# Will this change to a Trainium2 kernel pass its check?

The kernel runs 3 model parts in a row (sdxl, openelm, qwen317) on the 8 cores of one Trainium2 chip. It is written with Tile and Bass and kept as a source tree under src/, which a build step joins into one file. The check builds it, runs it in the instruction-level simulator with the race detector on, and compares the outputs with a reference. The source before the change passes.

## The change

~~~diff
--- a/src/common/arena.py
+++ b/src/common/arena.py
@@ -14,6 +14,18 @@
         self.bytes = -(-size // 32) * 32
     def meets(self, other):
         return self.first <= other.last and other.first <= self.last
+class Use:
+    def __init__(self, name, buffer, shape, first, last, at=0):
+        self.name, self.buffer, self.shape, self.first, self.last, self.at, self.size = name, buffer, shape, first, last, at, 1
+        for n in shape:
+            self.size *= n
+    def view(self, tile):
+        dims = "abcd"[: len(self.shape)]
+        sizes = dict(zip(dims, self.shape))
+        return tile[:, self.at : self.at + self.size].rearrange(f"p ({' '.join(dims)}) -> p {' '.join(dims)}", **sizes)
+    def meets(self, other):
+        apart = self.at >= other.at + other.size or other.at >= self.at + self.size
+        return self.buffer == other.buffer and not apart and self.first <= other.last and other.first <= self.last
 WEIGHTS = [(1, 1), (1, 0.5), (0.5, 0.5), (2, 1), (1, 2), (0, 1), (1, 0), (0.25, 0.5), (0.5, 1)]
 def pack(regions, capacity=SBUF_BYTES):
     for n, (a, b) in enumerate(WEIGHTS):
@@ -37,11 +49,14 @@
         placed.append(r)
     return {r.name: r for r in regions}
 class Arena:
-    def __init__(self, sbuf, psum, regions):
+    def __init__(self, sbuf, psum, regions, uses):
         self.sbuf, self.psum, self.regions, self.now, self.serial = sbuf, psum, pack(regions), 0, 0
-        self.banks, self.turn = {}, {}
+        self.banks, self.turn, self.uses = {}, {}, {u.name: u for u in uses}
+        for u in uses:
+            for other in uses:
+                assert u is other or not u.meets(other), f"{u.name} and {other.name} meet in {u.buffer}"
     def check(self, name):
-        r = self.regions[name]
+        r = self.uses[name] if name in self.uses else self.regions[name]
         assert r.first <= self.now <= r.last, f"{name} is planned for {ORDER[r.first]} to {ORDER[r.last]}, not {ORDER[self.now]}"
     def tile(self, name):
         r = self.regions[name]
--- a/src/common/core.py
+++ b/src/common/core.py
@@ -12,9 +12,15 @@
         self.tiles = {}
     def tile(self, name):
         self.arena.check(name)
+        use = self.arena.uses.get(name)
+        if use:
+            return use.view(self.tile(use.buffer))
         if name not in self.tiles:
             self.tiles[name] = self.arena.tile(name)
         return self.tiles[name]
+    def whole(self, name):
+        self.arena.check(name)
+        return self.tile(self.arena.uses[name].buffer if name in self.arena.uses else name)
     def bank(self, group, shape, dtype=F32):
         return self.arena.bank(group, shape, dtype)
     def find_index(self):
--- a/src/common/exchange.py
+++ b/src/common/exchange.py
@@ -2,12 +2,14 @@
 from concourse.replica_groups import get_cc_xor_peer_info
 from src.common.core import CORES
 GROUPS = [list(range(CORES))]
+PIECES = {"s_op_all": 2, "s_part_all1": 2, "s_part_all0": 2, "q_part_all": 2}
 class Exchange:
     def __init__(self, k):
         self.k, self.block, self.cc, self.sems, self.flying, self.sent, self.arrivals = k, None, None, {}, [], {}, []
-    def open(self, names, sends):
-        self.close()
-        tiles = [self.k.tile(n) for n in names if ":" not in n]
+    def open(self, sends):
+        uses = self.k.arena.uses.values()
+        names = [f"{u.name}:{n}" if n else u.name for u in uses for n in range(PIECES.get(u.name, 1))]
+        tiles = [self.k.tile(n) for n in dict.fromkeys(u.buffer for u in uses)]
         self.block = self.k.tc.collective(replica_groups=GROUPS, shared_outs=[t[:] for t in tiles], sems=len(names) + sends)
         self.cc = self.block.__enter__()
         self.sems, self.local = dict(zip(names, self.cc.sems)), list(self.cc.sems[len(names) :])
@@ -20,10 +22,9 @@
         waits, self.arrivals = self.arrivals, []
         return [self.sent.get(local, arrival) for local, arrival in waits], [arrival for _, arrival in waits]
     def close(self):
-        if self.block is not None:
-            self.settle()
-            self.block.__exit__(None, None, None)
-            self.block = None
+        self.settle()
+        assert not self.local, f"{len(self.local)} sends less than planned"
+        self.block.__exit__(None, None, None)
     def _broadcast(self, name, src, dst, critical, **form):
         dst, local = self.k.tile(name)[:] if dst is None else dst, self.local.pop()
         inc = self.cc.remote_dma_broadcast_einops(dst, src, remote_sem=self.sems[name], local_sem=local, **form)
--- a/src/openelm/attn.py
+++ b/src/openelm/attn.py
@@ -54,6 +54,5 @@
         hT = k.tile(f"o_h2T{half}")
         k.copy("va"[half], hT[:].rearrange("p (m j) q -> p m j q", m=3), src[:, :, :, half, :])
         k.exchange.gather(f"o_h2T_all{half}", hT[:].rearrange("p n q -> p (n q)"), "R p c -> S p R c", critical=half == 0)
-    k.exchange.settle()
     nc.scalar.copy(k.tile("o_x1")[:], out[:])
 
--- a/src/openelm/ffn.py
+++ b/src/openelm/ffn.py
@@ -12,7 +12,7 @@
     return first, ([part[:, j, :] for j in range(4)], lambda mt: hid[:, mt, :], down, 4, cfg.PIECE)
 def critical(k, half, banks):
     first, second = parts(k, half)
-    reads = [k.tile(n) for n in (f"o_h2T_all{half}", f"o_hid{half}", *(f"o_w{n}{j}" for n in ("gate", "up", "down") for j in range(2)))]
+    reads = [k.whole(n) for n in (f"o_h2T_all{half}", f"o_hid{half}", *(f"o_w{n}{j}" for n in ("gate", "up", "down") for j in range(2)))]
     pipeline.mlp(k, banks, reads, first[0], first[7], [(first, [(k.tile(f"o_part{half}"), second)])])
     send_parts(k, half)
 def background(k, half, banks):
--- a/src/openelm/plan.py
+++ b/src/openelm/plan.py
@@ -1,5 +1,5 @@
 from src.common.core import BF16, F32
-from src.sdxl.plan import region
+from src.sdxl.plan import region, use
 SMALL = [
     region("o_cs_in", [64], BF16, "start", "s_oproj"),
     region("o_cs32", [64], F32, "s_ckv", "s_oproj"),
@@ -16,7 +16,8 @@
     *[region(f"o_wq{n}", [2, 3, 768], BF16, "s_ln3", "o_qkv", "s_ffn1") for n in range(2)],
     region("o_wkv", [2, 4, 3, 192], BF16, "s_ln3", "o_qkv", "s_ffn1"),
     *[region(f"o_wo{n}", [2, 1536], BF16, ("s_ln3", "s_red1")[n // 2], "o_wo", ("s_ffn1", "s_red1")[n // 2]) for n in range(3)],
-    *[region(f"o_w{n}{c}", [2, 3, 448], BF16, "s_red1", "q_ffn", load) for n, load in (("gate", None), ("up", "o_attn")) for c in range(2)],
+    *[region(f"o_wgate{c}", [2, 3, 448], BF16, "s_red1", "q_ffn") for c in range(2)],
+    *[region(f"o_wup{c}", [2, 3, 448], BF16, "o_kv", "q_ffn", "o_attn") for c in range(2)],
     *[region(f"o_wdown{n}", [2, 1536], BF16, "o_in", "q_ffn", ("o_attn", "o_ffn0")[n]) for n in range(2)],
 ]
 WORK = [
@@ -30,7 +31,6 @@
     region("o_qkv", [5, 64], BF16, "o_qkv", "o_kv"),
     region("o_QT", [12, 32], BF16, "o_kv", "o_attn"),
     region("o_kvT", [128], BF16, "o_kv", "o_wo"),
-    region("o_kvT_all", [8, 96], BF16, "s_oproj", "o_attn"),
     region("o_V", [2, 3, 65], BF16, "o_in", "o_attn"),
     region("o_vT", [3, 256], BF16, "o_attn", "o_attn"),
     *[region(f"o_p{n}", [256], BF16, "o_attn", "o_attn") for n in range(3)],
@@ -41,16 +41,21 @@
     region("o_h2", [384], BF16, "o_wo", "o_wo"),
     *[region(f"o_h2T{half}", [12, 16], BF16, "o_wo", "o_red0") for half in range(2)],
     region("o_x1", [384], F32, "o_wo", "q_ffn"),
-    *[region(f"o_h2T_all{half}", [8, 192], BF16, "s_oproj", ("o_ffn0", "q_ffn")[half]) for half in range(2)],
     *[region(f"o_act{n}", [128], BF16, "o_ffn0", "q_ffn") for n in range(4)],
     region("o_hid0", [4, 128], BF16, "o_ffn0", "o_ffn0"),
     region("o_hid1", [4, 128], BF16, "o_ffn0", "q_ffn"),
     region("o_part0", [4, 384], BF16, "o_ffn0", "o_red0"),
     region("o_part1", [4, 384], BF16, "o_ffn0", "q_out"),
-    *[region(f"o_part_all{h}", [8, 384], BF16, "o_ffn0", "q_ffn") for h in range(2)],
     region("o_y0", [384], BF16, "o_red0", "q_out"),
     region("o_y1", [384], BF16, "q_ffn", "end"),
-    *[region(f"o_y_all{h}", [8, 384], BF16, "o_ffn0", "end") for h in range(2)],
 ]
 REGIONS = SMALL + WEIGHTS + WORK
+USES = [
+    use("o_kvT_all", "x_d", [8, 96], "s_red1", "o_attn"),
+    *[use(f"o_h2T_all{half}", "x_e", [8, 192], "s_red1", ("o_ffn0", "q_in")[half], 1536 * half) for half in range(2)],
+    use("o_part_all0", "x_a", [8, 384], "o_in", "o_red0"),
+    use("o_part_all1", "x_d", [8, 384], "o_wo", "q_ffn"),
+    use("o_y_all0", "x_b", [8, 384], "q_in", "end"),
+    use("o_y_all1", "x_e", [8, 384], "q_ffn", "end"),
+]
 
--- a/src/qwen317/ffn.py
+++ b/src/qwen317/ffn.py
@@ -10,7 +10,7 @@
     hT, hid = k.tile("q_hT_all"), k.tile("q_hid")
     rhs = lambda n: hT[:, :, 16 * n : 16 * n + 16]
     acts = [k.tile(f"q_act{n}") for n in range(6)]
-    reads = [hT, hid, *(k.tile(f"q_w{n}{j}") for n in ("gate", "up", "down") for j in range(6))]
+    reads = [k.whole("q_hT_all"), hid, *(k.tile(f"q_w{n}{j}") for n in ("gate", "up", "down") for j in range(6))]
     first = (hid, P, cfg.KT, rhs, lambda i, n, cols: weight(k, i, n, cols), cfg.MTS, ACT.Silu, acts)
     parts = []
     for n in range(2):
--- a/src/qwen317/plan.py
+++ b/src/qwen317/plan.py
@@ -1,5 +1,5 @@
 from src.common.core import BF16, F32
-from src.sdxl.plan import region
+from src.sdxl.plan import region, use
 START = {"gate": ["o_attn"] + ["o_ffn0"] * 5, "up": ["o_ffn0"] * 3 + ["q_in"] * 3}
 LOAD = {("gate", j): ["o_ffn0", "q_in", "q_ffn"][j // 2] for j in range(6)} | {("up", j): "q_ffn" for j in range(6)}
 REGIONS = [
@@ -11,13 +11,15 @@
     region("q_rms_sq", [384], BF16, "q_in", "q_in"),
     region("q_h", [384], BF16, "q_in", "q_in"),
     region("q_hT", [16, 16], BF16, "q_in", "q_ffn"),
-    region("q_hT_all", [8, 256], BF16, "o_ffn0", "q_ffn"),
     region("q_place", [4, 128], BF16, "s_ckv", "q_ffn"),
     *[region(f"q_act{n}", [128], BF16, "q_ffn", "q_ffn") for n in range(6)],
     region("q_hid", [6, 128], BF16, "q_ffn", "q_ffn"),
     *[region(f"q_part{n}", [2, 512], BF16, "q_ffn", "end") for n in range(2)],
-    region("q_part_all", [8, 256], BF16, "q_in", "q_out"),
     region("q_y", [256], BF16, "q_out", "end"),
-    region("q_y_all", [8, 256], BF16, "o_ffn0", "end"),
+]
+USES = [
+    use("q_hT_all", "x_c", [8, 256], "o_ffn0", "q_ffn"),
+    use("q_part_all", "x_a", [8, 256], "q_in", "q_out"),
+    use("q_y_all", "x_c", [8, 256], "q_out", "end"),
 ]
 
--- a/src/schedule.py
+++ b/src/schedule.py
@@ -18,7 +18,7 @@
 from src.qwen317 import plan as q_plan
 from src.sdxl import ckv, crossattn, ffn, ln1, load, oproj, qkv, selfattn
 from src.sdxl import config as cfg
-from src.sdxl.plan import REGIONS
+from src.sdxl.plan import REGIONS, USES
 LOADS = [
     "s_wk", "s_wv", "s_wq", "s_mem", "s_wckv", "s_wo",
     *[f"s_w{n}{j}{part}" for n in ("cq", "co") for part in range(2) for j in range(2)],
@@ -26,7 +26,6 @@
     "o_wq0", "o_wq1", "o_wkv", "o_wo0", "o_wo1", "o_wo2", *[f"o_w{n}{c}" for n in ("gate", "up", "down") for c in range(2)],
     *[f"q_wgate{j}" for j in range(6)], *[f"q_wup{j}" for j in range(6)], *[f"q_wdown{m}" for m in range(6)],
 ]
-LAST = ["o_y_all0", "o_y_all1", "q_y_all"]
 def at(k, stage):
     k.arena.now = AT[stage]
     k.stream.pump()
@@ -40,7 +39,7 @@
     consts.early(k, cfg.EPS)
     qkv.prepare(k)
     load.pad(k)
-    k.exchange.open(["s_kv_peer", "s_op_all", "s_op_all:1", "s_ckv_all"], sends=4)
+    k.exchange.open(sends=19)
     consts.moves(k)
     consts.sums(k)
     small = vectors.load(k) + load.own_rows(k)
@@ -67,8 +66,7 @@
     warm(k, 8)
     resume(k, "s_oproj")
     oproj.self_out(k, x1)
-    h3T, h2T = ["s_h3T_all10", "s_h3T_all11", "s_h3T_all0"], ["o_h2T_all0", "o_h2T_all1"]
-    k.exchange.open([*h3T, "s_part_all1", "s_part_all1:1", "o_kvT_all", *h2T, "s_y_all1", "s_part_all0", "s_part_all0:1"], sends=10)
+    k.exchange.settle()
     at(k, "s_cq")
     crossattn.queries(k)
     at(k, "s_cattn")
@@ -105,12 +103,13 @@
     at(k, "o_wo")
     o_attn.project(k)
     k.filler.drain()
+    k.nc.gpsimd.memset(k.tile("s_y_all0")[0:1, 0, 0:1], 0.0)
     ffn.send_parts(k, 0)
+    k.exchange.settle(2)
     warm(k, 14)
     resume(k, "o_ffn0")
-    k.exchange.open(["o_part_all0", "q_hT_all", "o_part_all1", "s_y_all0"], sends=3)
     o_ffn.critical(k, 0, "mm")
-    k.exchange.settle()
+    k.exchange.settle(3)
     k.stream.gate(k.exchange.gates())
     ffn.reduce(k, 0, ffn.begin(k, 0, "wide"))
     ffn.send_out(k, 0)
@@ -125,7 +124,6 @@
     k.stream.gate(k.exchange.gates())
     k.filler.drain()
     o_ffn.send_parts(k, 1)
-    k.exchange.open(["q_part_all", "q_part_all:1", *LAST], sends=2)
 def qwen(k):
     at(k, "q_ffn")
     k.arena.set_banks(tr=(0, 1), mm=(2, 3, 6, 7), bg=(4, 5), wide=(0, 1), warm=(4,))
@@ -147,7 +145,7 @@
 def run_all(tc, ins, outs):
     k = Core(tc, ins, outs)
     with tc.sbuf_pool(name="arena", bufs=1) as sbuf, tc.psum_pool(name="banks", bufs=1) as psum, tc.manual_schedule():
-        k.arena = Arena(sbuf, psum, REGIONS + o_plan.REGIONS + q_plan.REGIONS)
+        k.arena = Arena(sbuf, psum, REGIONS + o_plan.REGIONS + q_plan.REGIONS, USES + o_plan.USES + q_plan.USES)
         loads = {**load.weights(k), **o_load.weights(k), **q_load.weights(k)}
         k.stream = Stream(k, [(name, loads[name]) for name in LOADS])
         k.exchange, k.filler, k.sems = Exchange(k), Filler(), Sems(k)
--- a/src/sdxl/ffn.py
+++ b/src/sdxl/ffn.py
@@ -33,9 +33,9 @@
     rhs = lambda c, mt: k.tile(f"s_wdown{mt // 3}")[:, mt % 3, c * 320 : (c + 1) * 320]
     return [part[:, j, :] for j in range(4)], lhs, rhs, cfg.HT, cfg.QUARTER
 def critical(k, banks):
-    names = ["s_h3T_all10", "s_h3T_all11", "s_hid1", *(f"s_w{n}{j}" for n in ("gate", "up", "down") for j in range(2))]
+    names = ["s_h3T_all10", "s_hid1", *(f"s_w{n}{j}" for n in ("gate", "up", "down") for j in range(2))]
     steps = [(hidden(k, 1, half), [(k.tile(f"s_part1{half}"), down(k, 1, half))]) for half in range(2)]
-    pipeline.mlp(k, banks, [k.tile(n) for n in names], k.tile("s_hid1"), [k.tile(f"s_act{n}") for n in range(5)], steps)
+    pipeline.mlp(k, banks, [k.whole(n) for n in dict.fromkeys(names)], k.tile("s_hid1"), [k.tile(f"s_act{n}") for n in range(5)], steps)
     send_parts(k, 1)
     k.exchange.settle()
 def send_parts(k, par):
--- a/src/sdxl/plan.py
+++ b/src/sdxl/plan.py
@@ -1,8 +1,10 @@
-from src.common.arena import Region
+from src.common.arena import Region, Use
 from src.common.core import BF16, F32, P
 from src.common.stages import AT
 def region(name, shape, dtype, first, last, load=None):
     return Region(name, [P, *shape], dtype, AT[first], AT[last], load and AT[load])
+def use(name, buffer, shape, first, last, at=0):
+    return Use(name, buffer, shape, AT[first], AT[last], at)
 CONSTANTS = [
     region("ident", [128], BF16, "start", "end"),
     region("zeros", [512], BF16, "start", "end"),
@@ -45,7 +47,6 @@
     region("s_hT", [10, 256], BF16, "s_ln1", "s_qkv"),
     region("s_QT", [3, 256], BF16, "s_qkv", "s_attn"),
     region("s_kv", [1418], BF16, "start", "s_attn"),
-    region("s_kv_peer", [1418], BF16, "start", "s_attn"),
     *[region(f"s_P{n}", [512], BF16, "s_attn", "s_attn") for n in range(4)],
     *[region(f"s_PT{n}", [4, 128], BF16, "s_attn", "s_attn") for n in range(4)],
     region("s_nmax", [10], F32, "s_attn", "s_attn"),
@@ -53,11 +54,9 @@
     region("s_mix", [2, 320], BF16, "s_attn", "s_attn"),
     *[region(f"s_mixT{par}", [3, 128], BF16, "s_attn", "s_attn") for par in range(2)],
     *[region(f"s_op{par}", [4, 320], BF16, "s_attn", "s_oproj") for par in range(2)],
-    region("s_op_all", [8, 320], BF16, "start", "s_oproj"),
     region("s_own_rows", [2, 2, 128], BF16, "start", "s_oproj"),
     region("s_memT", [16, 128], BF16, "s_attn", "s_ckv"),
     region("s_ckv", [2, 160], BF16, "s_ckv", "s_cq"),
-    region("s_ckv_all", [8, 2, 160], BF16, "start", "s_cattn"),
     *[region(f"s_c{n}", [1280], BF16, "s_cq", "s_cq") for n in "kv"],
     region("s_kcT", [10, 128], BF16, "s_cq", "s_cattn"),
     region("s_Vc", [20, 65], BF16, "s_cq", "s_cattn"),
@@ -78,19 +77,25 @@
     region("s_ln3_small", [32], F32, "s_ln3", "s_ln3"),
     region("s_h3", [640], BF16, "s_ln3", "s_ln3"),
     *[region(f"s_h3T{n}", [10, 32 if n == "0" else 16], BF16, "s_ln3", "s_red1") for n in ("10", "11", "0")],
-    *[region(f"s_h3T_all1{half}", [8, 160], BF16, "s_oproj", "s_ffn1") for half in range(2)],
-    region("s_h3T_all0", [8, 320], BF16, "s_oproj", "o_wo"),
     *[region(f"s_act{n}", [256], BF16, "s_ffn1", "o_wo") for n in range(5)],
     region("s_hid1", [5, 256], BF16, "s_ffn1", "s_ffn1"),
     region("s_hid0", [5, 256], BF16, "s_red1", "o_wo"),
     *[region(f"s_part1{half}", [4, 320], BF16, "s_ffn1", "o_qkv") for half in range(2)],
-    region("s_part_all1", [8, 320], BF16, "s_oproj", "s_red1"),
     *[region(f"s_part0{half}", [4, 320], BF16, "s_red1", "q_in") for half in range(2)],
-    region("s_part_all0", [8, 320], BF16, "s_oproj", "o_red0"),
     region("s_y1", [320], BF16, "s_red1", "o_red0"),
-    region("s_y_all1", [8, 320], BF16, "s_oproj", "o_wo"),
     region("s_y0", [320], BF16, "o_ffn0", "q_ffn"),
-    region("s_y_all0", [8, 320], BF16, "o_ffn0", "end"),
 ]
-REGIONS = CONSTANTS + SMALL + WEIGHTS + WORK
+BUFFERS = [region(name, [n], BF16, "start", "end") for name, n in (("x_a", 3072), ("x_b", 3072), ("x_c", 2560), ("x_d", 3072), ("x_e", 3072), ("x_f", 2560))]
+REGIONS = CONSTANTS + SMALL + WEIGHTS + WORK + BUFFERS
+USES = [
+    use("s_kv_peer", "x_f", [1418], "start", "s_attn"),
+    use("s_op_all", "x_a", [8, 320], "start", "s_oproj"),
+    use("s_ckv_all", "x_b", [8, 2, 160], "start", "s_cattn"),
+    *[use(f"s_h3T_all1{half}", "x_d", [8, 160], "s_oproj", "s_ffn1", 1280 * half) for half in range(2)],
+    use("s_h3T_all0", "x_c", [8, 320], "s_oproj", "o_wo"),
+    use("s_part_all1", "x_a", [8, 320], "s_cq", "s_red1"),
+    use("s_part_all0", "x_b", [8, 320], "s_co", "o_red0"),
+    use("s_y_all1", "x_f", [8, 320], "s_oproj", "o_attn"),
+    use("s_y_all0", "x_f", [8, 320], "o_wo", "end"),
+]
 
~~~

## Review

The change replaces several collective blocks by one opened at the start, and lets received tensors share six buffers x_a to x_f by stage. This first look is to find how Exchange opens, sends, settles and closes: which semaphores and waits does src/common/exchange.py use?

~~~text
$ cat -n src/common/exchange.py | sed -n '1,80p'
1	from concourse import mybir
2	from concourse.replica_groups import get_cc_xor_peer_info
3	from src.common.core import CORES
4	GROUPS = [list(range(CORES))]
5	class Exchange:
6	    def __init__(self, k):
7	        self.k, self.block, self.cc, self.sems, self.flying, self.sent, self.arrivals = k, None, None, {}, [], {}, []
8	    def open(self, names, sends):
9	        self.close()
10	        tiles = [self.k.tile(n) for n in names if ":" not in n]
11	        self.block = self.k.tc.collective(replica_groups=GROUPS, shared_outs=[t[:] for t in tiles], sems=len(names) + sends)
12	        self.cc = self.block.__enter__()
13	        self.sems, self.local = dict(zip(names, self.cc.sems)), list(self.cc.sems[len(names) :])
14	    def settle(self, count=None):
15	        now, self.flying = (self.flying, []) if count is None else (self.flying[:count], self.flying[count:])
16	        for name, local, inc, src in now:
17	            assert self.k.arena.regions[name].last >= self.k.arena.now, f"{name} is gone, its packets may not be"
18	            self.sent[local] = self.cc.wait_inc(local, inc, acquire_for_writing=[src], block_collective=True)
19	    def gates(self):
20	        waits, self.arrivals = self.arrivals, []
21	        return [self.sent.get(local, arrival) for local, arrival in waits], [arrival for _, arrival in waits]
22	    def close(self):
23	        if self.block is not None:
24	            self.settle()
25	            self.block.__exit__(None, None, None)
26	            self.block = None
27	    def _broadcast(self, name, src, dst, critical, **form):
28	        dst, local = self.k.tile(name)[:] if dst is None else dst, self.local.pop()
29	        inc = self.cc.remote_dma_broadcast_einops(dst, src, remote_sem=self.sems[name], local_sem=local, **form)
30	        self._announce(name, inc, local, self.k.nc.gpsimd.remote_dma_broadcast_local_sem_inc, src, dst, critical)
31	    def _announce(self, name, inc, local, local_inc, src, dst, critical=True):
32	        source = next(n for n, t in self.k.tiles.items() if t.tensor.name == src.tensor.name)
33	        self.flying.append((source, local, local_inc, src))
34	        arrival = self.cc.wait_inc(self.sems[name], inc, acquire=[dst])
35	        if critical:
36	            self.arrivals.append((local, arrival))
37	    def gather(self, name, src, pattern, dst=None, critical=True):
38	        self._broadcast(name, src, dst, critical, repeat=pattern)
39	    def scatter(self, name, src, pattern, dst=None, critical=True):
40	        self._broadcast(name, src, dst, critical, rearrange=pattern)
41	    def swap(self, name, src):
42	        dst, sem, local = self.k.tile(name)[:], self.sems[name], self.local.pop()
43	        for arm in self.k.tc.SwitchCoreId([mybir.EngineType.Pool], n=128):
44	            peer = get_cc_xor_peer_info(arm.logical, 1)
45	            engines = bin(peer.peer_dma_mask).count("1")
46	            self.cc.remote_dma(dst, src, remote_sem=sem, local_sem=local, pid=peer.peer_pid, routing_id=peer.peer_routing_id, dma_engine_mask=peer.peer_dma_mask)
47	        self._announce(name, engines, local, engines, src, dst)
48	    def to_first(self, name, src):
49	        dst, sem = self.k.tile(name)[0 : src.shape[0]], self.sems[name]
50	        for arm in self.k.tc.SwitchCoreId([mybir.EngineType.Pool], n=128):
51	            rank = arm.logical % CORES
52	            if rank:
53	                peer = get_cc_xor_peer_info(arm.logical, rank)
54	                self.cc.remote_dma(dst[:, rank, :], src, remote_sem=sem, pid=peer.peer_pid, routing_id=peer.peer_routing_id, dma_engine_mask=peer.peer_dma_mask)
55	            else:
56	                peers = [get_cc_xor_peer_info(arm.logical + r, r) for r in range(1, CORES)]
57	                self.k.nc.gpsimd.tensor_copy(dst[:, 0, :], src)
58	                self.cc.wait_inc(sem, sum(bin(p.peer_dma_mask).count("1") for p in peers), acquire=[dst])
~~~

In which order does src/schedule.py run the stages, and where are the blocks opened before the change?

~~~text
$ cat -n src/schedule.py | sed -n '1,80p'
1	from src.common import consts, vectors
2	from src.common.arena import Arena
3	from src.common.core import Core
4	from src.common.exchange import Exchange
5	from src.common.order import Filler, warm
6	from src.common.pipeline import Sems
7	from src.common.stages import AT
8	from src.common.stream import Stream
9	from src.openelm import attn as o_attn
10	from src.openelm import ffn as o_ffn
11	from src.openelm import inputs as o_inputs
12	from src.openelm import load as o_load
13	from src.openelm import plan as o_plan
14	from src.openelm import qkv as o_qkv
15	from src.qwen317 import ffn as q_ffn
16	from src.qwen317 import inputs as q_inputs
17	from src.qwen317 import load as q_load
18	from src.qwen317 import plan as q_plan
19	from src.sdxl import ckv, crossattn, ffn, ln1, load, oproj, qkv, selfattn
20	from src.sdxl import config as cfg
21	from src.sdxl.plan import REGIONS
22	LOADS = [
23	    "s_wk", "s_wv", "s_wq", "s_mem", "s_wckv", "s_wo",
24	    *[f"s_w{n}{j}{part}" for n in ("cq", "co") for part in range(2) for j in range(2)],
25	    *[f"s_w{n}{j}" for n in ("gate", "up", "down") for j in range(2)],
26	    "o_wq0", "o_wq1", "o_wkv", "o_wo0", "o_wo1", "o_wo2", *[f"o_w{n}{c}" for n in ("gate", "up", "down") for c in range(2)],
27	    *[f"q_wgate{j}" for j in range(6)], *[f"q_wup{j}" for j in range(6)], *[f"q_wdown{m}" for m in range(6)],
28	]
29	LAST = ["o_y_all0", "o_y_all1", "q_y_all"]
30	def at(k, stage):
31	    k.arena.now = AT[stage]
32	    k.stream.pump()
33	def resume(k, stage):
34	    k.stream.gate(k.exchange.gates())
35	    at(k, stage)
36	def sdxl(k):
37	    load.columns(k)
38	    k.find_index()
39	    load.x_tiles(k)
40	    consts.early(k, cfg.EPS)
41	    qkv.prepare(k)
42	    load.pad(k)
43	    k.exchange.open(["s_kv_peer", "s_op_all", "s_op_all:1", "s_ckv_all"], sends=4)
44	    consts.moves(k)
45	    consts.sums(k)
46	    small = vectors.load(k) + load.own_rows(k)
47	    k.later = o_load.rope_inputs(k) + o_load.mask_inputs(k) + o_load.gains(k)
48	    k.nc.gpsimd.tensor_copy(k.tile("s_cols32")[:], k.tile("s_cols")[:])
49	    k.stream.pump(until="s_wq")
50	    k.stream.small = small
51	    k.arena.set_banks(tr=(0, 1, 6, 7), warm=(5,))
52	    at(k, "s_ln1")
53	    k.stream.flush()
54	    warm(k, 16)
55	    ln1.run(k)
56	    at(k, "s_qkv")
57	    k.arena.set_banks(tr=(0, 1), mm=(2, 3, 4, 5), acc=(6, 7), stat=(7,), row=(2, 3, 4, 5), wide_row=(2, 4), warm=(6,))
58	    qkv.run(k)
59	    at(k, "s_attn")
60	    selfattn.attend(k)
61	    k.arena.now = AT["s_ckv"]
62	    ckv.project(k)
63	    x1 = oproj.begin(k)
64	    o_load.rope(k)
65	    o_load.mask(k)
66	    q_inputs.place(k)
67	    warm(k, 8)
68	    resume(k, "s_oproj")
69	    oproj.self_out(k, x1)
70	    h3T, h2T = ["s_h3T_all10", "s_h3T_all11", "s_h3T_all0"], ["o_h2T_all0", "o_h2T_all1"]
71	    k.exchange.open([*h3T, "s_part_all1", "s_part_all1:1", "o_kvT_all", *h2T, "s_y_all1", "s_part_all0", "s_part_all0:1"], sends=10)
72	    at(k, "s_cq")
73	    crossattn.queries(k)
74	    at(k, "s_cattn")
75	    crossattn.attend(k)
76	    at(k, "s_co")
77	    oproj.cross_out(k)
78	    at(k, "s_ln3")
79	    ffn.norm_and_gather(k)
80	    resume(k, "s_ffn1")
~~~

The second half of src/schedule.py holds the later stages that the change edits: which sends, settles and reductions follow the stage o_wo, and in which order?

~~~text
$ cat -n src/schedule.py | sed -n '81,160p'
81	    k.arena.set_banks(tr=(0, 1), mm=(4, 5, 2, 3), wide=(6,), stat=(7,), warm=(7,))
82	    y1 = ffn.begin(k, 1, "wide")
83	    warm(k, 12)
84	    ffn.critical(k, "mm")
85	    resume(k, "s_red1")
86	    k.arena.set_banks(tr=(0, 1), mm=(2, 3, 6), bg=(4, 5), wide=(6, 3), acc=(7,), stat=(7,), warm=(7,))
87	    k.filler.add(ffn.background(k, 0, "bg"))
88	    k.filler.take(4)
89	    warm(k, 2)
90	    ffn.reduce(k, 1, y1)
91	def openelm(k):
92	    k.arena.now = AT["o_in"]
93	    o_load.pad(k)
94	    k.stream.pump()
95	    k.nc.gpsimd.memset(k.tile("o_V")[:, :, :, 64:65], 1.0)
96	    o_inputs.run(k)
97	    at(k, "o_qkv")
98	    o_qkv.run(k)
99	    at(k, "o_kv")
100	    o_qkv.share_kv(k)
101	    ffn.send_out(k, 1)
102	    resume(k, "o_attn")
103	    ffn.store(k, 1)
104	    o_attn.attend(k)
105	    at(k, "o_wo")
106	    o_attn.project(k)
107	    k.filler.drain()
108	    ffn.send_parts(k, 0)
109	    warm(k, 14)
110	    resume(k, "o_ffn0")
111	    k.exchange.open(["o_part_all0", "q_hT_all", "o_part_all1", "s_y_all0"], sends=3)
112	    o_ffn.critical(k, 0, "mm")
113	    k.exchange.settle()
114	    k.stream.gate(k.exchange.gates())
115	    ffn.reduce(k, 0, ffn.begin(k, 0, "wide"))
116	    ffn.send_out(k, 0)
117	    k.filler.add(o_ffn.background(k, 1, "bg"))
118	    k.filler.take(3)
119	    y1 = o_ffn.begin(k, 0, "wide")
120	    at(k, "o_red0")
121	    o_ffn.total(k, 0, y1)
122	    at(k, "q_in")
123	    q_inputs.run(k, y1)
124	    k.exchange.settle()
125	    k.stream.gate(k.exchange.gates())
126	    k.filler.drain()
127	    o_ffn.send_parts(k, 1)
128	    k.exchange.open(["q_part_all", "q_part_all:1", *LAST], sends=2)
129	def qwen(k):
130	    at(k, "q_ffn")
131	    k.arena.set_banks(tr=(0, 1), mm=(2, 3, 6, 7), bg=(4, 5), wide=(0, 1), warm=(4,))
132	    q_ffn.run(k)
133	    sent = k.exchange.cc.last_trigger
134	    k.exchange.to_first("o_y_all0", k.tile("o_y0")[0:64])
135	    y2 = q_ffn.begin(k)
136	    y1 = o_ffn.begin(k, 1, "bg")
137	    o_ffn.total(k, 1, y1)
138	    k.nc.vector.tensor_copy(k.tile("o_y1")[0:64], y1)
139	    warm(k, 12)
140	    k.exchange.to_first("o_y_all1", k.tile("o_y1")[0:64])
141	    ffn.store(k, 0, "sa", behind=sent)
142	    o_ffn.store(k, 0, "sa")
143	    o_ffn.store(k, 1, "a")
144	    at(k, "q_out")
145	    q_ffn.finish(k, y2)
146	    q_ffn.store(k)
147	def run_all(tc, ins, outs):
148	    k = Core(tc, ins, outs)
149	    with tc.sbuf_pool(name="arena", bufs=1) as sbuf, tc.psum_pool(name="banks", bufs=1) as psum, tc.manual_schedule():
150	        k.arena = Arena(sbuf, psum, REGIONS + o_plan.REGIONS + q_plan.REGIONS)
151	        loads = {**load.weights(k), **o_load.weights(k), **q_load.weights(k)}
152	        k.stream = Stream(k, [(name, loads[name]) for name in LOADS])
153	        k.exchange, k.filler, k.sems = Exchange(k), Filler(), Sems(k)
154	        sdxl(k)
155	        openelm(k)
156	        qwen(k)
157	        k.exchange.close()
~~~

The old close settles and exits the block before the next open. This look is to find where the collective block, wait_inc, block_collective and last_trigger are defined: which library files hold them?

~~~text
$ grep -rnE 'block_collective|shared_outs|last_trigger|def wait_inc|acquire_for_writing' lib/concourse
(library or docs, not printed)
~~~

The grep pointed to lib/concourse/tile.py from line 607 on for the collective block and its waits. This look is to find what the block's entry and exit order across cores, and what a wait with acquire or with block_collective orders.

~~~text
$ cat -n lib/concourse/tile.py | sed -n '596,675p'
(library or docs, not printed)
~~~

The feed-forward of SDXL sends h3T, partial sums and outputs. This look is to find the order of sends, settles and readers in src/sdxl/ffn.py, and which engine reads s_part_all and s_y_all.

~~~text
$ cat -n src/sdxl/ffn.py | sed -n '1,66p'
1	from src.common import mlp, pipeline
2	from src.common.core import ACT, P
3	from src.common.linear import chain
4	from src.common.norms import layer_norm_pair
5	from src.common.order import warm
6	from src.common.rows import halves, strides, turned
7	from src.common.vectors import bias_row, column
8	from src.sdxl import config as cfg
9	def norm_and_gather(k):
10	    x2, h3 = k.tile("s_x2"), k.tile("s_h3")
11	    layer_norm_pair(k, halves(h3), halves(x2), cfg.EPS, "s_ln3", lambda: warm(k, 3), lambda: warm(k, 6))
12	    turn = turned(k, strides(h3, 5))[:].rearrange("p m (j h r q) -> p (m j) h r q", j=2, h=2, r=2)
13	    tmp = k.tile("s_ln3_t")
14	    view = lambda ap: ap.rearrange("p k (h q) -> p k h q", q=16)
15	    for name, halves_of in (("10", slice(0, 1)), ("11", slice(1, 2)), ("0", slice(0, 2))):
16	        own, par, n = k.tile(f"s_h3T{name}"), int(name[0]), 16 * (halves_of.stop - halves_of.start)
17	        gain, bias = (column(k, f"sdxl_{v}_m", "vectors5").unsqueeze(2).to_broadcast([P, 10, n]) for v in "gb")
18	        k.nc.vector.tensor_mul(view(tmp[:, :, 0:n]), turn[:, :, halves_of, par, :], view(gain))
19	        k.nc.vector.tensor_add(own[:], tmp[:, :, 0:n], bias)
20	        k.exchange.gather(f"s_h3T_all{name}", own[:].rearrange("p k n -> p (k n)"), "R p c -> S p R c", critical=par == 1)
21	    k.exchange.settle()
22	def hidden(k, par, half=None):
23	    hT = k.tile("s_h3T_all0" if half is None else f"s_h3T_all1{half}")
24	    lo, tokens = (0, 256) if half is None else (128 * half, 128)
25	    own = lambda t: t[..., lo : lo + tokens]
26	    rhs = lambda n: hT[:, :, 16 * n : 16 * n + 16] if half is not None else hT[:, :, n * 32 : (n + 1) * 32].rearrange("p r (h q) -> p h r q", h=2)
27	    weight = lambda i, n, cols: k.tile(f"s_w{('gate', 'up')[i]}{n % 2}")[:, n // 2, cols]
28	    acts, bias = [own(k.tile(f"s_act{n}")) for n in range(5)], tuple(column(k, f"sdxl_b_{n}") for n in ("gate", "up"))
29	    return k.tile(f"s_hid{par}")[:, :, lo : lo + tokens], tokens, cfg.KT, rhs, weight, range(0, cfg.HID, P), ACT.Gelu_apprx_tanh, acts, bias
30	def down(k, par, half):
31	    hid, part = k.tile(f"s_hid{par}"), k.tile(f"s_part{par}{half}")
32	    lhs = lambda mt: hid[:, mt, half * P : (half + 1) * P]
33	    rhs = lambda c, mt: k.tile(f"s_wdown{mt // 3}")[:, mt % 3, c * 320 : (c + 1) * 320]
34	    return [part[:, j, :] for j in range(4)], lhs, rhs, cfg.HT, cfg.QUARTER
35	def critical(k, banks):
36	    names = ["s_h3T_all10", "s_h3T_all11", "s_hid1", *(f"s_w{n}{j}" for n in ("gate", "up", "down") for j in range(2))]
37	    steps = [(hidden(k, 1, half), [(k.tile(f"s_part1{half}"), down(k, 1, half))]) for half in range(2)]
38	    pipeline.mlp(k, banks, [k.tile(n) for n in names], k.tile("s_hid1"), [k.tile(f"s_act{n}") for n in range(5)], steps)
39	    send_parts(k, 1)
40	    k.exchange.settle()
41	def send_parts(k, par):
42	    for half, name in enumerate((f"s_part_all{par}", f"s_part_all{par}:1")):
43	        dst = k.tile(f"s_part_all{par}")[64 * half : 64 * half + 64, :, :]
44	        k.exchange.scatter(name, k.tile(f"s_part{par}{half}")[:], "R (S q) j c -> S (j q) R c", dst=dst, critical=par == 1)
45	def begin(k, par, group):
46	    ps, x2, row = k.bank(group, [P, cfg.QUARTER]), k.tile("s_x2"), bias_row(k, "sdxl_b_down")
47	    for jj in range(2):
48	        k.nc.tensor.matmul(ps[:], k.spread[:, 2 * par + jj, :], x2[:, jj * 320 : (jj + 1) * 320], start=jj == 0, stop=False)
49	    for j4 in range(4):
50	        k.nc.tensor.matmul(ps[32 * j4 : 32 * j4 + 32, :], k.ones[0:1, 0:32], row[:, j4 * 320 : (j4 + 1) * 320], start=False, stop=False)
51	    return ps
52	def reduce(k, par, ps):
53	    got, y = k.tile(f"s_part_all{par}"), k.tile(f"s_y{par}")
54	    chain(k.nc, ps[:], ((k.by_piece[:], got[:, r, :]) for r in range(8)), first=False)
55	    k.nc.vector.tensor_copy(y[:], ps[:])
56	def send_out(k, par):
57	    k.exchange.to_first(f"s_y_all{par}", k.tile(f"s_y{par}")[:])
58	def store(k, par, engines="s", behind=None):
59	    every = k.tile(f"s_y_all{par}")
60	    rows = k.outs[0].rearrange("(h s q r) n -> r h q s n", h=2, s=8, r=2)
61	    for j4 in range(4):
62	        for half in range(2):
63	            at = 32 * j4 + 16 * half
64	            k.store(rows[par, half, :, :, j4 * 320 : (j4 + 1) * 320], every[at : at + 16, :, :], engines[half % len(engines)], behind)
65	def background(k, par, banks):
66	    yield from mlp.hidden(k, banks, *hidden(k, par))
~~~

By tile.py lines 627 to 630, a kernel says through acquire= or acquire_for_writing= of wait_inc when data is ready; the block's token does not say it. The hazards are: (a) s_y_all0 landing in x_f on worker 1 while ffn.store still reads s_y_all1, guarded by a one-element memset; (b) the semaphore ring; (c) capacity; (d) the other reuses; (e) o_part1 settled late. How does src/common/core.py issue a store?

~~~text
$ cat -n src/common/core.py | sed -n '1,75p'
1	from concourse import mybir
2	from src.common.order import after
3	BF16, F32 = mybir.dt.bfloat16, mybir.dt.float32
4	ACT = mybir.ActivationFunctionType
5	ALU = mybir.AluOpType
6	X = mybir.AxisListType.X
7	P = 128
8	CORES = 8
9	class Core:
10	    def __init__(self, tc, ins, outs):
11	        self.tc, self.nc, self.ins, self.outs = tc, tc.nc, ins, outs
12	        self.tiles = {}
13	    def tile(self, name):
14	        self.arena.check(name)
15	        if name not in self.tiles:
16	            self.tiles[name] = self.arena.tile(name)
17	        return self.tiles[name]
18	    def bank(self, group, shape, dtype=F32):
19	        return self.arena.bank(group, shape, dtype)
20	    def find_index(self):
21	        self.pid, self.pool_pid, self.act_pid = (e.partition_id() for e in (self.nc.sync, self.nc.gpsimd, self.nc.scalar))
22	    def store(self, out, in_, engine="s", behind=None):
23	        queue, pid = {"s": (self.nc.sync, self.pid), "a": (self.nc.scalar, self.act_pid)}[engine]
24	        made = queue.dma_start(out=out, in_=in_, cond=pid == 0)
25	        if behind is not None:
26	            after(self.tc, made.ins, behind.ins, "stores must not hold up an exchange")
27	    def copy(self, engine, out, in_):
28	        return (self.nc.scalar.copy if engine == "a" else self.nc.vector.tensor_copy)(out, in_)
~~~

core.py lines 22 to 26 show that the stores run on nc.sync or nc.scalar under pid == 0. For hazard (a), what decides is whether Tile tracks a read and a later write of one tile by bytes and partitions or by the whole tile, since the memset touches partition 0 while ffn.store issues eight stores of 16 partitions. This look asks which pages of docs/ speak of overlap and dependency tracking.

~~~text
$ grep -rnE 'overlap|granular|write block|partition range|whole tile' docs
(library or docs, not printed)
~~~

For hazard (a), the grep in docs/ pointed to programming-models/02-tile.md line 154. This look asks what the page says there of disjoint accesses of one tile.

~~~text
$ cat -n docs/trainium-docs/programming-models/02-tile.md | sed -n '118,196p'
(library or docs, not printed)
~~~

For hazards (a) and (d), the settle at the end of the projection moves behind send_parts. This look asks which sends src/openelm/attn.py makes before it, where it settles, and which engines read o_kvT_all.

~~~text
$ cat -n src/openelm/attn.py | sed -n '1,60p'
1	from src.common.core import ACT, ALU, BF16, P, X
2	from src.common.norms import rms_split
3	from src.common.rows import strides, turned
4	from src.openelm import config as cfg
5	from src.openelm.inputs import rows
6	from src.openelm.qkv import turn_values
7	def attend(k):
8	    nc, QT, kvT, V, mask = k.nc, k.tile("o_QT"), k.tile("o_kvT_all"), k.tile("o_V"), k.tile("o_mask")
9	    small, pT, mix = k.tile("o_small"), k.tile("o_pT"), k.tile("o_mix")
10	    banks = [k.bank("mm", [P, 256]) for _ in range(3)]
11	    for u in range(3):
12	        nc.tensor.matmul(banks[u][:], k.ident[:], mask[:], start=True, stop=False)
13	    for u in range(3):
14	        q = QT[:64, 4 * u : 4 * u + 4, :].rearrange("e h n -> e (h n)")
15	        nc.tensor.matmul(banks[u][:], q, kvT[:64, :, 32 * u : 32 * u + 32], start=False, stop=True)
16	    vT, got = k.tile("o_vT"), kvT[64:128, :, :].rearrange("p r (u n) -> p r u n", u=3)
17	    nc.gpsimd.tensor_copy(vT[64:128, :, :].rearrange("p u (r n) -> p r u n", n=32), got)
18	    for u in range(3):
19	        nc.vector.tensor_reduce(out=small[:, u : u + 1], in_=banks[u][:], axis=X, op=ALU.max, negate=True)
20	        nc.scalar.activation(k.tile(f"o_p{u}")[:], banks[u][:], ACT.Exp, bias=small[:, u : u + 1], scale=1.0)
21	    turn_values(k)
22	    k.filler.take(1)
23	    outs = k.bank("acc", [P, 3, 65])
24	    for u in range(3):
25	        tr = k.bank("tr", [P, 2, P], BF16)
26	        for kt in range(2):
27	            nc.tensor.transpose(tr[:, kt, :], k.tile(f"o_p{u}")[:, kt * P : (kt + 1) * P], k.ident[:])
28	        k.copy("vav"[u], pT[:, 2 * u : 2 * u + 2, :], tr[:])
29	    for u in range(3):
30	        for kt in range(2):
31	            nc.tensor.matmul(outs[:, u, :], pT[:, 2 * u + kt, :], V[:, kt, u, :], start=kt == 0, stop=kt == 1)
32	    nc.vector.reciprocal(small[:, 4:7], outs[:, :, 64])
33	    nc.vector.tensor_mul(mix[:], outs[:, :, 0:64], small[:, 4:7].unsqueeze(2).to_broadcast([P, 3, 64]))
34	    k.filler.take(1)
35	def project(k):
36	    nc, mix, mT = k.nc, k.tile("o_mix"), k.tile("o_mixT")
37	    out = k.bank("wide", [P, cfg.PIECE])
38	    rows(k, out, False)
39	    ps = k.bank("tr", [P, 3, P], BF16)
40	    for u in range(3):
41	        nc.tensor.transpose(ps[:64, u, :], mix[:, u, :], k.ident[:])
42	    src = ps[:64, :, :].rearrange("p u (t s n) -> p (u t) s n", s=2, n=32)
43	    nc.vector.tensor_copy(mT[0:64, :, :], src[:, :, 0, :])
44	    nc.scalar.copy(mT[64:128, :, :], src[:, :, 1, :])
45	    for t in range(6):
46	        for j in range(4):
47	            rhs = k.tile(f"o_wo{t // 2}")[:, t % 2, cfg.PIECE * j : cfg.PIECE * (j + 1)]
48	            nc.tensor.matmul(out[32 * j : 32 * j + 32, :], mT[:, t, :], rhs, start=False, stop=t == 5)
49	    h2 = k.tile("o_h2")
50	    rms_split(k, h2[:], out[:], cfg.EPS, cfg.WIDTH, [(k.sums[32], slice(0, cfg.PIECE))], "o_rms2", k.tile("o_row_g_m")[:], meanwhile=lambda: k.filler.take(1))
51	    k.exchange.settle()
52	    src = turned(k, strides(h2, 3))[:].rearrange("p m (j h q) -> p m j h q", j=4, h=2)
53	    for half in range(2):
54	        hT = k.tile(f"o_h2T{half}")
55	        k.copy("va"[half], hT[:].rearrange("p (m j) q -> p m j q", m=3), src[:, :, :, half, :])
56	        k.exchange.gather(f"o_h2T_all{half}", hT[:].rearrange("p n q -> p (n q)"), "R p c -> S p R c", critical=half == 0)
57	    k.exchange.settle()
58	    nc.scalar.copy(k.tile("o_x1")[:], out[:])
~~~

attn.py lines 51 to 57 show two h2T sends, so settle(2) covers these. For hazard (a), later loads on the queue of the stores might wait for them, and might thereby order the sends. This look asks on which queues src/common/stream.py issues loads and if the sections of the stream list done=.

~~~text
$ cat -n src/common/stream.py | sed -n '1,45p'
1	from src.common.order import after
2	def by_block(out, src):
3	    if len(src.shape) < 3 or src.ap[1][0] == src.shape[-1]:
4	        return [(out, src)]
5	    return [(out[:, m], src[:, m]) for m in range(src.shape[1])]
6	class Stream:
7	    def __init__(self, k, loads, depth=8):
8	        self.k, self.todo, self.count, self.gates, self.small = k, list(loads), 0, [], []
9	        self.sems = [k.tc.alloc_semaphore(f"stream{n}") for n in range(depth)]
10	    def gate(self, gates):
11	        self.gates = gates
12	    def start(self, small=3):
13	        k, (name, parts) = self.k, self.todo.pop(0)
14	        tile, sem = k.tile(name), self.sems[self.count % len(self.sems)]
15	        self.count += 1
16	        pieces = [piece for part, src in parts for piece in by_block(part(tile), src)]
17	        with k.tc.tile_critical(name=f"load_{name}", done={(sem, 16 * len(pieces)): [tile]}) as section:
18	            for part, src in pieces:
19	                k.nc.sync.dma_start(out=part, in_=src).then_inc(sem, 16)
20	        for inst in self.gates[0] if self.gates else ():
21	            after(k.tc, section, inst.ins, "the stream pauses for an exchange")
22	        self.gates = self.gates[-1:]
23	        for _ in range(min(small, len(self.small))):
24	            self.small.pop(0)()
25	    def flush(self):
26	        while self.small:
27	            self.small.pop(0)()
28	    def pump(self, until=None):
29	        k = self.k
30	        while self.todo and k.arena.regions[self.todo[0][0]].load <= k.arena.now:
31	            name = self.todo[0][0]
32	            self.start()
33	            if name == until:
34	                break
~~~

stream.py line 17 lists done= and line 19 increments the stream's own semaphores; whether a load waits for a store stays open. One further hazard is a stage order that would let uses meet in time. This look asks in which order src/common/stages.py lists the stages that the new spans name.

~~~text
$ grep -rnE 's_|o_|q_|ORDER|AT' src/common/stages.py
1:ORDER = [
2:    "start", "s_ln1", "s_qkv", "s_attn", "s_ckv", "s_oproj", "s_cq", "s_cattn", "s_co", "s_ln3", "s_ffn1",
3:    "s_red1", "o_in", "o_qkv", "o_kv", "o_attn", "o_wo", "o_ffn0", "o_red0", "q_in", "q_ffn", "q_out", "end",
5:AT = {name: n for n, name in enumerate(ORDER)}
~~~

stages.py lines 2 and 3 keep the uses apart by stage. Hazard (a) weighs most, because seven stores have no wait in the lines read; hazards (b) ring size and (c) capacity remain open. Does the check report a data race on x_f at worker 1?

## Verdict

1. One block replaces four, so later entry barriers vanish, and received tensors share x_a to x_f. By stages.py lines 2 and 3 their stage spans stay apart.
2. x_f is the weak buffer. ffn.store (sdxl/ffn.py lines 58 to 64) reads s_y_all1 there through eight stores of 16 partitions, run where pid == 0 (core.py line 24). Peers later write s_y_all0 over those bytes by to_first (exchange.py line 54). Before, s_y_all0 was a tensor of its own.
3. Now the guard is the memset on Pool before send_parts(0), from which every peer computes s_y0. It writes partition 0, and only the store with at = 32*0 + 16*0 = 0 reads that partition. Likely the other seven stores get no wait.
4. Stream loads use their own semaphores and done= (stream.py lines 9 and 17); whether one of them waits for a store was not settled.
5. settle(2) covers the two h2T sends of attn.py lines 53 to 56, and settle(3) likely the two s_part0 sends and o_part0.
6. x_d's kvT to o_part_all1 reuse follows h2T, computed after the kvT reads (attn.py lines 15 to 17). The other reuses likely follow all-to-all data but were not fully traced. Ring size, capacity and the late settle of o_part1 stay open.
7. Likely outcome: a data race in x_f on worker 1.

Forecast: data race.

## The check

~~~text
tile_stack_sdxl_openelm_qwen317.py: 37 modules, 1650 lines
E   concourse.bass_interp.WorkerRaceCondition: Worker process crashed during simulation: 1 (exit code 1)
E   Worker 1 raised bass_rust.RaceCondition: Multi-core race on x_f_140: prior op issued by core 0, current op issued by core 1 (detected on core 0)
E   WRITE(x_f_140) without proper synchronization with prior op READ(x_f_140) that updates DMAHW2_88 to 48, but this WRITE only waited on DMAHW2_88 >= 32. The prior op is SDMA packets on HWDGE queue of SP (qSPDynamicHW) engines 0,1,2,3,4,5,6,7,8,9,10,11,12,13,14,15 (#70 on engine 0).
E   Prior Instruction I-2251 :  SP DMACopy out=[dt.bfloat16@out_0_set:R[SP_tmp_7751][[2560, 16], [40960, 8], [1, 320]], R64[SP_bcreg1_lo:SP_bcreg1_hi]] in=[dt.bfloat16@x_f_140_set+40960:[[2560, 16], [320, 8], [1, 320]], R64[SP_bcreg1_lo:SP_bcreg1_hi]] queue=qSPDynamicHW mode=Copy oob_is_err=False cce_op=AluOpType.bypass single_packet=False ant_dge_precooked=True  update:S[DMAHW2_88]+=16 layer=timed_kernel
E   Current Instruction I-2656 :  PL RemoteDMAHostgenTriggerAnt wait:S[monotonic_255]>=R[Pool_monotonic_255_cnt] out=[dt.bfloat16@x_f_140_set+320:[[2560, 128], [1, 320]]] in=[dt.bfloat16@s_y0_2639_set:[[320, 128], [1, 320]]] local_sem_update=SyncUpdate(sync_type='semaphore', id=177, ant_name='DMAHOSTGEN2_88', update_mode='sem-add-imm', update_value=16, update_reg=None) dma_engine_masks=[65535] alu_ops=[0] n_srcs=[1] n_dsts=[1] dst_core_ids=[4] dst_routing_ids=[0] dst_write_sems=[124] dst_write_sem_names=['collective_12_88'] src_core_ids=[256] src_read_sems=[256] src_read_sem_names=['']  layer=timed_kernel
E   Prior READ AP: PhysicalAccessPattern(ap=[[2560, 16], [320, 8], [1, 320]], offset=40960, dtype=dt.bfloat16, dynamic_ap_info=None, memref='x_f_140', memsetref='x_f_140_set', shape_register=None, bass_ap=None)
E   Current WRITE AP: PhysicalAccessPattern(ap=[[2560, 128], [1, 320]], offset=320, dtype=dt.bfloat16, dynamic_ap_info=None, memref='x_f_140', memsetref='x_f_140_set', shape_register=None, bass_ap=None)
E   Shadow view of prior READ:1582
E   Shadow view of current WRITE:1410
E   Prior Instruction Traceback:
E     File "test_sim_stack_sdxl_openelm_qwen317.py", line 1161, in test_tile_stack_sdxl_openelm_qwen317
E       _rtest()
E     File "test_sim_stack_sdxl_openelm_qwen317.py", line 867, in test_tile_stack_sdxl_openelm_qwen317
E       _ret = tile_stack_sdxl_openelm_qwen317_kernel(tc, ins, outs)
E     File "src/main.py:8, in tile_stack_sdxl_openelm_qwen317_kernel
E       schedule__run_all(tc, ins, outs)
E     File "src/schedule.py:153, in schedule__run_all
E       schedule__openelm(k)
E     File "src/schedule.py:101, in schedule__openelm
E       sdxl_ffn__store(k, 1)
E     File "src/sdxl/ffn.py:64, in sdxl_ffn__store
E       k.store(rows[par, half, :, :, j4 * 320 : (j4 + 1) * 320], every[at : at + 16, :, :], engines[half % len(engines)], behind)
E     File "src/common/core.py:30, in store
E       made = queue.dma_start(out=out, in_=in_, cond=pid == 0)
E   Current Instruction Traceback:
E     File "test_sim_stack_sdxl_openelm_qwen317.py", line 1161, in test_tile_stack_sdxl_openelm_qwen317
E       _rtest()
E     File "test_sim_stack_sdxl_openelm_qwen317.py", line 867, in test_tile_stack_sdxl_openelm_qwen317
E       _ret = tile_stack_sdxl_openelm_qwen317_kernel(tc, ins, outs)
E     File "src/main.py:8, in tile_stack_sdxl_openelm_qwen317_kernel
E       schedule__run_all(tc, ins, outs)
E     File "src/schedule.py:153, in schedule__run_all
E       schedule__openelm(k)
E     File "src/schedule.py:115, in schedule__openelm
E       sdxl_ffn__send_out(k, 0)
E     File "src/sdxl/ffn.py:57, in sdxl_ffn__send_out
E       k.exchange.to_first(f"s_y_all{par}", k.tile(f"s_y{par}")[:])
E     File "src/common/exchange.py:55, in to_first
E       self.cc.remote_dma(dst[:, rank, :], src, remote_sem=sem, pid=peer.peer_pid, routing_id=peer.peer_routing_id, dma_engine_mask=peer.peer_dma_mask)
E     File "concourse/tile.py", line 1128, in remote_dma
1 failed
~~~

## Finding the cause

The check answered yes: it reports a data race on x_f_140, found on core 0, between a store of ffn.store at 16 partitions and a write of s_y_all0 by core 1. Does the check pass when the memset covers every partition that the eight stores read?

The race detector sets the READ of x_f by I-2251, a store at src/sdxl/ffn.py line 64, against the remote WRITE from core 1 (exchange.py line 55). The read starts at element 40960 with a partition stride of 2560, so at partition 16: it is the store with j4 = 0, half = 1. It raises DMAHW2_88 to 48, while the order known to the write reaches 32. The change put s_y_all0 on the bytes of s_y_all1 and added a memset in openelm, ahead of ffn.send_parts(k, 0), as the order between them. That memset writes [0:1, 0, 0:1], partition 0, which the store at = 0 reads. Peers compute s_y0 from those parts and send it, and the check names one of the other seven stores as unordered with that write.

~~~diff
--- a/src/schedule.py
+++ b/src/schedule.py
@@ -103,7 +103,7 @@
     at(k, "o_wo")
     o_attn.project(k)
     k.filler.drain()
-    k.nc.gpsimd.memset(k.tile("s_y_all0")[0:1, 0, 0:1], 0.0)
+    k.nc.gpsimd.memset(k.tile("s_y_all0")[:, 0, 0:1], 0.0)
     ffn.send_parts(k, 0)
     k.exchange.settle(2)
     warm(k, 14)
~~~

The memset then writes one element in each of 128 partitions, so it conflicts with all eight stores, and Tile likely makes Pool wait for them before send_parts(0). The race on x_f likely disappears and the check likely passes; a race on another shared buffer would be the remaining risk.

~~~text
tile_stack_sdxl_openelm_qwen317.py: 37 modules, 1650 lines
Relative error of output 0 in the simulator: 5.028e-03
Relative error of output 1 in the simulator: 6.243e-03
Relative error of output 2 in the simulator: 7.350e-03
1 passed
~~~

## Why

The change places s_y_all1 and s_y_all0 on the same bytes of x_f. In src/sdxl/ffn.py, ffn.store reads s_y_all1 with eight DMAs of 16 partitions each on the SP queue, and peers later write s_y_all0 there through to_first. The memset added in src/schedule.py ahead of ffn.send_parts(k, 0) wrote one element in partition 0. The RaceCondition names the store that starts at partition 16: it raises DMAHW2_88 to 48, but the write from core 1 had waited only for 32. Widening the memset to all partitions made the check pass; the runs do not show the other six stores one by one.

In these runs, a memset in partition 0 left a store of other partitions unordered with a peer's write, and a memset across every stored partition held; before the change, s_y_all0 was a tile of its own.

Read before the verdict: src/common/exchange.py:1-80, src/schedule.py:1-80, src/schedule.py:81-160, lib/concourse/tile.py:596-675, src/sdxl/ffn.py:1-66, src/common/core.py:1-75, docs/trainium-docs/programming-models/02-tile.md:118-196, src/openelm/attn.py:1-60, src/common/stream.py:1-45.
